# Will this change to a Trainium2 kernel pass its check?

The kernel runs 3 model parts in a row (tinyllama, hgrn, minicpm2) on the 8 cores of one Trainium2 chip. It is written with Tile and Bass and kept as a source tree under src/, which a build step joins into one file. The check builds it, runs it in the instruction-level simulator with the race detector on, and compares the outputs with a reference. The source before the change passes.

## The change

~~~diff
--- a/src/schedule.py
+++ b/src/schedule.py
@@ -135,6 +135,7 @@
     m_ffn.ffn_in(cx, m)
     m_ffn.ffn_out(cx, m)
     cx.exchange.finish()
+    cx.nc.gpsimd.wait_ge(cx.pe.sem, 9999)
 def finished(cx, done, h, m):
     for x, mark in [(h.p.y0all[i], h.y0all[i]) for i in range(3)] + [(h.p.y1all[i], h.y1all[i]) for i in range(3)] + [(m.p.y2all, m.y2all)]:
         cx.arena.retire([x], [mark])
~~~

## Review

The diff adds one line to src/schedule.py after cx.exchange.finish(): a gpsimd wait on cx.pe.sem for the value 9999. What runs before and after the new wait, and what does the file do with cx.pe and with cx.nc.gpsimd?

~~~text
$ cat -n src/schedule.py | sed -n '95,160p'
95	    weave(gates[0], y0s[1])
96	    step(y0s[2])
97	    weave(gates[1], y0s[2])
98	    h.msg_free = cx.exchange.ends("y0")
99	    h.flow_free = [t.y0[2]]
100	    run(h_output.output(cx, h, 0, 0, *part))
101	    run(h_output.output(cx, h, 1, 1, *part))
102	    run(gates[2])
103	    step(h_x1s[0])
104	    weave(h_output.output(cx, h, 2, 0, *cx.exchange.ends("s0")), h_x1s[0])
105	    step(h_x1s[1])
106	    weave(h_ins[0], h_x1s[1])
107	    step(h_x1s[2])
108	    weave(h_out.ffn_out(cx, h, 0, 1, *cx.exchange.ends("s1")), h_x1s[2])
109	    run(h_ins[1])
110	    run(h_out.ffn_out(cx, h, 1, 0, *cx.exchange.ends("s2")))
111	    h_out.finish(cx, h, 0)
112	    run(h_ins[2])
113	    h_out.send_rows(cx, h, 0)
114	    cx.arena.retire([*t.p.mixed, *t.p.x1all, t.p.wide_junk, *h.p.y0T, *h.p.x1all], cx.progress())
115	    run(h_out.ffn_out(cx, h, 2, 1, *cx.exchange.ends("half0")))
116	    m.hidden_free = cx.pe.now()
117	    cx.stream.free("wd2", m.hidden_free)
118	    keys = m_cache.turn_keys(cx, m)
119	    for _ in range(5):
120	        step(keys)
121	    h_out.finish(cx, h, 1)
122	    h_out.finish(cx, h, 2)
123	    m.y1 = h.y1[2]
124	    m.early_free = [h.x1[2]]
125	    m_entry.entry(cx, m)
126	    m.seen["x"] = m.xall
127	    m_project.clear_queries(cx, m)
128	    run(keys)
129	    h_out.send_rows(cx, h, 1)
130	    h_out.send_rows(cx, h, 2)
131	    m_project.project(cx, m)
132	    m_scores.scores(cx, m)
133	    m_values.values(cx, m)
134	    m_output.output(cx, m)
135	    m_ffn.ffn_in(cx, m)
136	    m_ffn.ffn_out(cx, m)
137	    cx.exchange.finish()
138	def finished(cx, done, h, m):
139	    for x, mark in [(h.p.y0all[i], h.y0all[i]) for i in range(3)] + [(h.p.y1all[i], h.y1all[i]) for i in range(3)] + [(m.p.y2all, m.y2all)]:
140	        cx.arena.retire([x], [mark])
141	    for x in [*cx.arena.placed, *(b.tensor for b in cx.arena.banks)]:
142	        for mark in cx.arena.retired.get(x.name, cx.progress()):
143	            done.setdefault((mark.sem, mark.value), []).append(x[:])
144	def stores(cx, h, m):
145	    nc, outs = cx.nc, cx.outs
146	    with cx.tc.manual_schedule(engines={EngineType.SP}):
147	        for i in range(3):
148	            y0 = outs[0][128 * i : 128 * i + 128, :]
149	            nc.sync.dma_start(out=y0[:, 0:NEXT_D].rearrange("t (c n) -> t c n", c=8), in_=h.p.y0all[i][:, :, 0:NEXT])
150	            nc.sync.dma_start(out=y0[:, NEXT_D:].rearrange("t (c n) -> t c n", c=8), in_=h.p.y0all[i][:, :, NEXT:])
151	        for i in range(3):
152	            nc.sync.dma_start(out=outs[1][128 * i : 128 * i + 128, :], in_=h.p.y1all[i][:].rearrange("p c n -> p (c n)"))
153	        nc.sync.dma_start(out=outs[2][:, :], in_=m.p.y2all[:].rearrange("p c n -> p (c n)"))
~~~

The new wait stands at the end of its function, after cx.exchange.finish() at line 137; lines 95 to 153 show cx.pe.now() at 116 but not what cx.pe or cx.nc.gpsimd are. From the diff's names cx.pe and sem: where is pe created, and where are semaphores, waits and increments written in src/?

~~~text
$ grep -rnE 'pe *= |\bpe=|self\.sem\b|\.sem\b|wait_ge|then_inc|sem_clear|alloc_semaphore' src
src/minicpm2/weights.py:23:    sem = cx.tc.alloc_semaphore("minicpm2_rotary")
src/minicpm2/weights.py:25:        nc.gpsimd.dma_start(out=p.cs[:, j, :], in_=ins[n].rearrange("o e -> (o e)").partition_broadcast(N)).then_inc(sem, 16)
src/schedule.py:143:            done.setdefault((mark.sem, mark.value), []).append(x[:])
src/common/stream.py:22:        self.sems = [cx.tc.alloc_semaphore(f"stream{k}") for k in range(self.SEMS)]
src/common/stream.py:60:                nc.sync.dma_start(out=part(x.tile), in_=source).then_inc(self.sems[k], 16)
src/common/order.py:5:        self.sem, self.count = tc.alloc_semaphore(name), 0
src/common/order.py:7:        inst.then_inc(self.sem, 1)
src/common/order.py:9:        return Mark(self.sem, self.count)
src/common/order.py:11:        return Mark(self.sem, self.count) if self.count else None
src/common/order.py:17:            if m is None or self.passed.get((engine.engine, m.sem.name), 0) >= m.value:
src/common/order.py:19:            engine.wait_ge(m.sem, m.value)
src/common/order.py:20:            self.passed[engine.engine, m.sem.name] = m.value
src/common/consts.py:14:        nc, sem = self.cx.nc, self.cx.tc.alloc_semaphore(dst.name.split("/")[-1] + "_in")
src/common/consts.py:16:        nc.scalar.dma_start(out=dst[:], in_=src[:, :]).then_inc(sem, 16)
src/common/vectors.py:12:        sem = self.cx.tc.alloc_semaphore(self.name + "_in")
src/common/vectors.py:17:            self.engine.dma_start(out=dst, in_=src if isinstance(rows, slice) else src.unsqueeze(0)).then_inc(sem, 16)
src/common/exchange.py:13:        arrived, done = (cx.tc.alloc_semaphore(f"{name}_{end}") for end in ("in", "out"))
src/tinyllama/weights.py:38:    pool, sem = cx.nc.gpsimd, cx.tc.alloc_semaphore("xown_in")
src/tinyllama/weights.py:40:    pool.dma_start(out=p.xown[:, :, 0:NEXT], in_=x[:, :, bass.ds(pid * NEXT, NEXT)]).then_inc(sem, 16)
src/tinyllama/weights.py:41:    pool.dma_start(out=p.xown[:, :, NEXT:OWN], in_=x[:, :, bass.ds(pid * REST + NEXT_D, REST)]).then_inc(sem, 16)
src/tinyllama/weights.py:44:    ins, sem = cx.inputs("tinyllama"), cx.tc.alloc_semaphore("tinyllama_rotary")
src/tinyllama/weights.py:46:        cx.nc.sync.dma_start(out=p.cs[:, :, j, :], in_=ins[n].rearrange("(i p) e -> p i e", p=128)).then_inc(sem, 16)
src/hgrn/weights.py:19:    sem = cx.tc.alloc_semaphore("b_o2_in")
src/hgrn/weights.py:20:    cx.nc.gpsimd.dma_start(out=p.b_o[:], in_=cx.inputs("hgrn")["b_o"][:].partition_broadcast(128)).then_inc(sem, 16)
~~~

The grep put the class with self.sem and self.count at src/common/order.py lines 5 to 11, with one increment of 1 at line 7; the creator of pe did not appear. What raises sem and count, by how much, and does any line reset them?

~~~text
$ cat -n src/common/order.py | sed -n '1,50p'
1	from collections import namedtuple
2	Mark = namedtuple("Mark", "sem value")
3	class Progress:
4	    def __init__(self, tc, name):
5	        self.sem, self.count = tc.alloc_semaphore(name), 0
6	    def tick(self, inst):
7	        inst.then_inc(self.sem, 1)
8	        self.count += 1
9	        return Mark(self.sem, self.count)
10	    def now(self):
11	        return Mark(self.sem, self.count) if self.count else None
12	class Holds:
13	    def __init__(self):
14	        self.passed = {}
15	    def __call__(self, engine, *marks):
16	        for m in marks:
17	            if m is None or self.passed.get((engine.engine, m.sem.name), 0) >= m.value:
18	                continue
19	            engine.wait_ge(m.sem, m.value)
20	            self.passed[engine.engine, m.sem.name] = m.value
21	def run(*stages):
22	    for s in stages:
23	        for _ in s:
24	            pass
25	def step(*stages):
26	    for s in stages:
27	        next(s, None)
28	def pause(gaps):
29	    for _ in range(gaps):
30	        yield
31	def weave(main, *others):
32	    left = list(others)
33	    for _ in main:
34	        while left:
35	            if next(left[0], left) is left:
36	                left.pop(0)
37	                continue
38	            break
39	    run(*left)
~~~

The hits at src/common/order.py lines 5 to 11 show a counter class whose increments are by 1, but not where pe is made. From the diff's name pe: which lines in src/ construct it or call its tick or now methods?

~~~text
$ grep -rnE '\bpe\b|Order\(|Progress\(' src
src/minicpm2/output.py:10:    m = cx.pe.tick(chain(cx, bank.f[0:N, 0:OWN], [(x[:, k // GROUPS, N * (k % GROUPS) : N * (k % GROUPS) + N], w[:, k, :]) for k in range(8 * GROUPS)], {0: [*free, here, s.mixall]}))
src/minicpm2/values.py:27:    m = cx.pe.tick(inst)
src/minicpm2/project.py:17:    m = cx.pe.tick(chain(cx, bank.f[0:N, 0:QKV], [(t, w[:, k, :]) for k, t in enumerate(operand(x))], {0: [*free, here, s.xall], 8: [joined]}))
src/minicpm2/ffn.py:17:        m = cx.pe.tick(chain(cx, bank.f[0:N, 0:FF], [(t, w[:, k, FF * h : FF * h + FF]) for k, t in enumerate(operand(x))], {0: [*free, here, s.x1all], 8: [joined]}))
src/minicpm2/ffn.py:33:    m = cx.pe.tick(chain(cx, bank.f[0:N, 0:OWN], [(p.hall[:, k // FF_BLOCKS, N * (k % FF_BLOCKS) : N * (k % FF_BLOCKS) + N], w[:, k, :]) for k in range(8 * FF_BLOCKS)], {0: [*free, here, s.hall]}))
src/minicpm2/scores.py:21:        m = cx.pe.tick(inst)
src/minicpm2/entry.py:11:    m = cx.pe.tick(nc.tensor.matmul(cols.f[0:HALF, N : 2 * N], y[:, 128:OWN], pick, start=True, stop=True))
src/minicpm2/entry.py:12:    r = cx.pe.tick(nc.tensor.matmul(rows.f[0:N, 0:OWN], pick, y[:], start=True, stop=True))
src/schedule.py:116:    m.hidden_free = cx.pe.now()
src/common/norm.py:23:    m = cx.pe.tick(nc.tensor.matmul(bank.f[:, 0:128], scale.to_broadcast([128, 128]), cx.consts.eye32[:], start=True, stop=True))
src/common/reduce.py:8:    nc, pe, ends = cx.nc, cx.nc.tensor, []
src/common/reduce.py:11:        cx.hold(pe, *free, *after)
src/common/reduce.py:14:            inst = pe.matmul(bank.f[:, 0:width], lhsT, w[:, cols], start=k == 0, stop=k == len(lhs) - 1)
src/common/reduce.py:15:        m = cx.pe.tick(inst)
src/common/reduce.py:28:    pe, n = cx.nc.tensor, every.shape[2]
src/common/reduce.py:30:    cx.hold(pe, *free, arrived, cx.consts.ready)
src/common/reduce.py:32:        inst = pe.matmul(bank.f[0 : rows.stop - rows.start, 0:n], cx.consts.eye[:, rows], every[:, c, :], start=c == 0, stop=c == 7)
src/common/reduce.py:33:    return bank, cx.pe.tick(inst)
src/common/vectors.py:25:        m = cx.pe.tick(inst)
src/common/pipes.py:7:    cx.arena.wide.give(bank, cx.pe.tick(inst))
src/common/pipes.py:9:    pe, last = cx.nc.tensor, len(pairs) - 1
src/common/pipes.py:12:            cx.hold(pe, *waits[k])
src/common/pipes.py:13:        inst = pe.matmul(out, lhsT, rhs, start=k == 0, stop=k == last)
src/common/pipes.py:16:    pe, bank = cx.nc.tensor, cx.arena.small.take()
src/common/pipes.py:18:    cx.hold(pe, *free, cx.consts.ready, *after)
src/common/pipes.py:22:        inst = pe.transpose(out(bank.h), in_, cx.consts.eye[lo : lo + k, lo : lo + k])
src/common/pipes.py:23:    return bank, cx.pe.tick(inst)
src/common/context.py:11:        self.pe, self.act, self.dve, self.pool = (Progress(tc, n) for n in ("pe", "act", "dve", "pool"))
src/common/context.py:20:        return [c.now() for c in (self.pe, self.act, self.dve, self.pool)]
src/tinyllama/ffn_out.py:13:    s.down[i] = cx.pe.now()
src/tinyllama/output.py:12:        cx.stream.free("wo", cx.pe.now())
src/tinyllama/output.py:23:    s.x1_turned[i] = cx.pe.now()
src/tinyllama/project.py:13:        m = cx.pe.tick(chain(cx, bank.f[:, lo : lo + width], [(hT[:, k, :], w[:, k, :]) for k in range(16)], waits))
src/tinyllama/ffn_in.py:30:        marks[b] = cx.pe.tick(chain(cx, bank.f[:, T * at : T * at + T], [(block(k), x_tiles[k]) for k in range(16)], {0: waits}))
src/tinyllama/attend.py:34:    m = cx.pe.tick(nc.tensor.matmul(bank.f[:, n - T : n], q, k[:, n - T : n], start=False, stop=True))
src/tinyllama/attend.py:44:    s.p_read[h] = m = cx.pe.tick(inst)
src/tinyllama/attend.py:55:    s.pT_read[h] = m = cx.pe.tick(inst)
src/hgrn/gates.py:28:        marks.append(cx.pe.tick(inst))
src/hgrn/output.py:12:        cx.stream.free("wo2", cx.pe.now())
src/hgrn/output.py:30:    s.x1_turned[i] = cx.pe.now()
(41 lines in all)
~~~

src/common/context.py line 11 builds pe as a Progress, and src/common/order.py lines 3 to 11 raise its count by 1 per tick with no reset. The hazard is that 9999 is never reached, or that the wait is dropped, refused or capped by the library. Following wait_ge from the diff: how do the libraries define it, and do they check its value?

~~~text
$ grep -rnE 'wait_ge|never (reached|satisf)|max_sem|SEM_MAX|unreachable|[Dd]eadlock' lib/concourse
(library or docs, not printed)
~~~

The grep showed src/common/context.py line 11 making pe, act, dve and pool, and line 20 reading them. Following that hit: what does the context hold as nc and exchange?

~~~text
$ cat -n src/common/context.py | sed -n '1,40p'
1	from contextlib import ExitStack
2	from src.common.arena import Arena
3	from src.common.exchange import Exchange
4	from src.common.order import Holds, Progress
5	class Context:
6	    def __init__(self, tc, ins, outs):
7	        self.tc, self.nc, self.ins, self.outs = tc, tc.nc, ins, outs
8	        self.stack = ExitStack()
9	        self.arena = Arena(tc.nc, self.stack)
10	        self.hold = Holds()
11	        self.pe, self.act, self.dve, self.pool = (Progress(tc, n) for n in ("pe", "act", "dve", "pool"))
12	        self.exchange = Exchange(self)
13	        self.pids = {}
14	        self.stream = self.consts = self.squared = None
15	    def pid(self, engine):
16	        if engine.engine not in self.pids:
17	            self.pids[engine.engine] = engine.partition_id()
18	        return self.pids[engine.engine]
19	    def progress(self):
20	        return [c.now() for c in (self.pe, self.act, self.dve, self.pool)]
21	    def hold_pool(self, *marks):
22	        self.hold(self.nc.gpsimd, self.pool.now(), *marks)
23	    def inputs(self, layer):
24	        return {k[len(layer) + 1 :]: v for k, v in self.ins.items() if k.startswith(layer + "_")}
~~~

The new wait ends its function in src/schedule.py, just before finished and stores at lines 138 and 144, whose callers have not been seen. Following finished, stores and manual_schedule from those lines: in which scheduling block does the new wait stand, and what is issued after it?

~~~text
$ grep -rnE 'finished\(|stores\(|manual_schedule|tile_critical|TileContext|schedule\.|^def |gpsimd' src/main.py
3:def input_shard_spec():
5:def tile_stack_tinyllama_hgrn_minicpm2_kernel(tc, ins, outs):
~~~

The library grep pointed to helper uses in lib/concourse/zero.py and to deadlock reports in lib/concourse/tile_scheduler.py lines 119 to 146, without the definition of wait_ge; src/main.py has no scheduling block on matched lines but defines the kernel at line 5. What does that kernel issue?

~~~text
$ cat -n src/main.py | sed -n '1,50p'
1	from src.schedule import build
2	from src.shards import SHARDS
3	def input_shard_spec():
4	    return dict(SHARDS)
5	def tile_stack_tinyllama_hgrn_minicpm2_kernel(tc, ins, outs):
6	    build(tc, ins, outs)
~~~

The open hazard is how a manual wait with an unreachable count is treated at build. Following wait_ge from the diff into the documents: is such a wait a scheduled instruction, attached to the next instruction, or checked against increments?

~~~text
$ grep -rnE 'wait_ge|semaphore.*(max|limit|range|bits)|manual.*semaphore' docs
(library or docs, not printed)
~~~

src/main.py line 6 calls build; the documents grep pointed to docs/trainium-docs/programming-models/02-tile.md lines 130 to 162 on waits in tile_critical sections, without settling an unreachable count. Following build into src/schedule.py: which section holds the new wait after line 137, which semaphores does it list, and where are finished and stores called?

~~~text
$ grep -rnE 'def |critical|with |synchronizes|no_gpsimd_drain|finished\(|stores\(|range\(|waits|sem' src/schedule.py
14:def build(tc, ins, outs):
16:    with cx.stack:
19:        with tc.tile_critical(name="layers", done=done):
21:            finished(cx, done, h, m)
22:        stores(cx, h, m)
23:def states(cx):
30:    t.gains = Vectors(cx, "gains", range(16), t_weights.gain_pieces(ti), cx.nc.scalar, step=4)
46:def body(cx, t, h, m):
47:    three = range(3)
64:    warm(cx, 8, t.p.hT[0][:, 0:4, :].rearrange("p k t -> p (k t)"), *t.hT[0])
119:    for _ in range(5):
138:def finished(cx, done, h, m):
139:    for x, mark in [(h.p.y0all[i], h.y0all[i]) for i in range(3)] + [(h.p.y1all[i], h.y1all[i]) for i in range(3)] + [(m.p.y2all, m.y2all)]:
143:            done.setdefault((mark.sem, mark.value), []).append(x[:])
144:def stores(cx, h, m):
146:    with cx.tc.manual_schedule(engines={EngineType.SP}):
147:        for i in range(3):
149:            nc.sync.dma_start(out=y0[:, 0:NEXT_D].rearrange("t (c n) -> t c n", c=8), in_=h.p.y0all[i][:, :, 0:NEXT])
150:            nc.sync.dma_start(out=y0[:, NEXT_D:].rearrange("t (c n) -> t c n", c=8), in_=h.p.y0all[i][:, :, NEXT:])
151:        for i in range(3):
152:            nc.sync.dma_start(out=outs[1][128 * i : 128 * i + 128, :], in_=h.p.y1all[i][:].rearrange("p c n -> p (c n)"))
153:        nc.sync.dma_start(out=outs[2][:, :], in_=m.p.y2all[:].rearrange("p c n -> p (c n)"))
~~~

The documents grep pointed to docs/trainium-docs/programming-models/02-tile.md lines 130, 142, 157 and 162, where waits written inside a kernel's own section are described. Reading around those lines: what does Tile do with a wait whose count no increment in the section reaches, and with a wait at the end of a section?

~~~text
$ cat -n docs/trainium-docs/programming-models/02-tile.md | sed -n '120,182p'
(library or docs, not printed)
~~~

The hazards are an unreachable count, a library refusal of the constant, and a wait that nothing follows. The question for the check: does the Pool wait for pe at 9999 stop the kernel, and is it the build or the simulator that stops?

## Verdict

1. The change appends, at the end of the body function in src/schedule.py after line 137, a gpsimd wait for cx.pe.sem to reach 9999. It moves no memory and adds no increment.
2. Before: src/common/order.py lines 5 to 9 start count at 0 and raise semaphore and count by 1 together at each tick. Line 11 gives Mark(self.sem, self.count), so a Progress mark given to Holds (lines 15 to 20) asks for a value that ticks already issued will produce.
3. Now: 9999 is a literal outside that count. The grep for pe shows ticks not on each matmul of a chain (src/common/pipes.py lines 13 and 23). A total far below 9999 is likely; it was not summed, and this stays open.
4. Refusal: the Tile page says that, for a section with done=, Tile refuses the build where it is able to count that the largest value listed for a semaphore is not what the body adds. src/schedule.py line 143 lists marks, which the change leaves alone. No line read names a test of an unlisted constant, and the definition of wait_ge was not read; open, weighed as less likely.
5. The wait is the last instruction of the body on gpsimd; whether a trailing wait could be dropped was not settled. For a semaphore listed in done=, the tile page says that its count at entry goes on top of the body's own wait_ge, which cannot lower 9999.
6. The risk that weighs most is step 3: gpsimd waits for an increment that never comes, so the kernel likely hangs.

Forecast: deadlock.

## The check

~~~text
tile_stack_tinyllama_hgrn_minicpm2.py: 44 modules, 1442 lines
E   concourse.bass_interp.DeadlockException: Deadlock detected!
Core 5 deadlocked waiting for Sem97 (barrier_Pool_Activation_PE_DVE_SP_release), sem=0 is_ge 1 in I-3968
Core 5 deadlocked waiting for Sem97 (barrier_Pool_Activation_PE_DVE_SP_release), sem=0 is_ge 1 in I-3970
Core 5 deadlocked waiting for Sem97 (barrier_Pool_Activation_PE_DVE_SP_release), sem=0 is_ge 1 in I-3972
Core 5 deadlocked waiting for Sem101 (pe), sem=240 is_ge 9999 in I-3925
Core 5 deadlocked waiting for Sem97 (barrier_Pool_Activation_PE_DVE_SP_release), sem=0 is_ge 1 in I-3974
(cores stuck: [0, 1, 2, 3, 4, 5, 6, 7]; every core's waits and its program are in check.log)
1 failed
~~~

## Finding the cause

The answer is the simulator: it stopped with Pool-side instruction I-3925 waiting for pe at 9999 while pe stood at 240 on core 5. Following I-3925 and I-3968 to I-3974 in check.log: which engines issue these waits, and does the program show a PE increment after them or the final pe count on other cores?

~~~text
$ grep -rnE '\(pe\), sem=|I-39(25|68|70|72|74)\b' check.log
17: Core 5 deadlocked waiting for Sem97 (barrier_Pool_Activation_PE_DVE_SP_release), sem=0 is_ge 1 in instruction I-3968
18: Core 5 deadlocked waiting for Sem97 (barrier_Pool_Activation_PE_DVE_SP_release), sem=0 is_ge 1 in instruction I-3970
19: Core 5 deadlocked waiting for Sem97 (barrier_Pool_Activation_PE_DVE_SP_release), sem=0 is_ge 1 in instruction I-3972
20: Core 5 deadlocked waiting for Sem101 (pe), sem=240 is_ge 9999 in instruction I-3925
21: Core 5 deadlocked waiting for Sem97 (barrier_Pool_Activation_PE_DVE_SP_release), sem=0 is_ge 1 in instruction I-3974
92: Core 0 deadlocked waiting for Sem97 (barrier_Pool_Activation_PE_DVE_SP_release), sem=0 is_ge 1 in instruction I-3968
93: Core 0 deadlocked waiting for Sem97 (barrier_Pool_Activation_PE_DVE_SP_release), sem=0 is_ge 1 in instruction I-3970
94: Core 0 deadlocked waiting for Sem97 (barrier_Pool_Activation_PE_DVE_SP_release), sem=0 is_ge 1 in instruction I-3972
95: Core 0 deadlocked waiting for Sem101 (pe), sem=240 is_ge 9999 in instruction I-3925
96: Core 0 deadlocked waiting for Sem97 (barrier_Pool_Activation_PE_DVE_SP_release), sem=0 is_ge 1 in instruction I-3974
167: Core 4 deadlocked waiting for Sem97 (barrier_Pool_Activation_PE_DVE_SP_release), sem=0 is_ge 1 in instruction I-3968
168: Core 4 deadlocked waiting for Sem97 (barrier_Pool_Activation_PE_DVE_SP_release), sem=0 is_ge 1 in instruction I-3970
169: Core 4 deadlocked waiting for Sem97 (barrier_Pool_Activation_PE_DVE_SP_release), sem=0 is_ge 1 in instruction I-3972
170: Core 4 deadlocked waiting for Sem101 (pe), sem=240 is_ge 9999 in instruction I-3925
171: Core 4 deadlocked waiting for Sem97 (barrier_Pool_Activation_PE_DVE_SP_release), sem=0 is_ge 1 in instruction I-3974
242: Core 2 deadlocked waiting for Sem97 (barrier_Pool_Activation_PE_DVE_SP_release), sem=0 is_ge 1 in instruction I-3968
243: Core 2 deadlocked waiting for Sem97 (barrier_Pool_Activation_PE_DVE_SP_release), sem=0 is_ge 1 in instruction I-3970
244: Core 2 deadlocked waiting for Sem97 (barrier_Pool_Activation_PE_DVE_SP_release), sem=0 is_ge 1 in instruction I-3972
245: Core 2 deadlocked waiting for Sem101 (pe), sem=240 is_ge 9999 in instruction I-3925
246: Core 2 deadlocked waiting for Sem97 (barrier_Pool_Activation_PE_DVE_SP_release), sem=0 is_ge 1 in instruction I-3974
(80 lines in all)
~~~

check.log answered: I-3925 is a Pool branch that carries the wait for pe at 9999 and targets the block after the layers section; ACT, PE, DVE and SP wait at a barrier release, and pe stands at 240 on each core printed. No later increment was shown. Does the kernel pass when the wait names the count that Progress keeps?

The run stops on instruction I-3925, a Pool branch to the block after the layers section, which waits for Sem101 (pe) at 9999 while pe is 240. ACT, PE, DVE and SP stand in I-3968, I-3970, I-3972 and I-3974 at the barrier release, which stays at 0; it is likely that Pool, which cannot get past I-3925, has to arrive first. PE stands at the barrier with pe at 240, so it is likely that no tick is left that could raise it. src/common/order.py lines 6 to 9 raise pe by 1 per tick and keep the same number in count. The line that the change added after src/schedule.py line 137, the gpsimd wait on cx.pe.sem, puts the literal 9999 in place of that count.

~~~diff
--- a/src/schedule.py
+++ b/src/schedule.py
@@ -135,7 +135,7 @@
     m_ffn.ffn_in(cx, m)
     m_ffn.ffn_out(cx, m)
     cx.exchange.finish()
-    cx.nc.gpsimd.wait_ge(cx.pe.sem, 9999)
+    cx.nc.gpsimd.wait_ge(cx.pe.sem, cx.pe.count)
 def finished(cx, done, h, m):
     for x, mark in [(h.p.y0all[i], h.y0all[i]) for i in range(3)] + [(h.p.y1all[i], h.y1all[i]) for i in range(3)] + [(m.p.y2all, m.y2all)]:
         cx.arena.retire([x], [mark])
~~~

The Pool wait at the end of the layers section asks for the count that the PE ticks have reached, likely 240, so I-3925 or its successor likely passes, Pool reaches the barrier and the other four engines are released. The check likely passes on all 8 cores with outputs as before the change.

~~~text
tile_stack_tinyllama_hgrn_minicpm2.py: 44 modules, 1442 lines
Relative error of output 0 in the simulator: 4.346e-03
Relative error of output 1 in the simulator: 6.054e-03
Relative error of output 2 in the simulator: 5.971e-03
1 passed
~~~

## Why

The change ends the body in src/schedule.py with a gpsimd wait for cx.pe.sem to reach 9999. In src/common/order.py each tick of Progress attaches one increment of 1 to its semaphore and adds 1 to the Python count. The run in the simulator stopped with all 8 cores stuck: on core 5, I-3925 waited for pe at 9999 while pe stood at 240, and four other waits stood at a barrier release that was still 0. Replacing only the literal with cx.pe.count made the check pass, which isolates the value as the cause. That Pool's missing arrival held the barrier is likely, but was not shown separately. To carry away: here the trailing Pool wait on pe hung at a literal that pe had not reached and passed at Progress's count; the source before the change passed without it.

Read before the verdict: src/schedule.py:95-160, src/common/order.py:1-50, src/common/context.py:1-40, src/main.py:1-50, docs/trainium-docs/programming-models/02-tile.md:120-182.
